# Will this change to a Trainium2 kernel pass its check?

The kernel runs 3 model parts in a row (gte, moonl, ernie) on the 8 cores of one Trainium2 chip. It is written with Tile and Bass and kept as a source tree under src/, which a build step joins into one file. The check builds it, runs it in the instruction-level simulator with the race detector on, and compares the outputs with a reference. The source before the change passes.

## The change

~~~diff
--- a/src/common/attention.py
+++ b/src/common/attention.py
@@ -27,6 +27,7 @@
             mix(n - 2)
         if i < len(ahead):
             score(ahead[i])
+        a.beside_pe(n)
     for n in (last - 1, last):
         pe.wait_ge(s.p, a.t0 + n + 1)
         mix(n)
@@ -48,6 +49,7 @@
             for out, cols in a.weights(h, i):
                 last = act.activation(out, a.bank_t(h, i)[:, cols], ACT.Exp, scale=a.scale)
             last.then_inc(s.p, 1)
+            a.beside_act(a.t * h + i)
 def dve(k, a):
     dve, s = k.nc.vector, k.s
     def maxima(n):
--- a/src/common/sems.py
+++ b/src/common/sems.py
@@ -7,7 +7,7 @@
     "zb", "nz", "ns", "nc", "nq", "ng", "nl", "nr", "nt", "no",
     "mtd", "op", "gt", "up", "ga", "hd", "dn", "pt", "su",
     "ro", "mt8", "mtp", "mtc", "lt", "la", "lx", "lz", "ltt", "rk", "rq", "qx", "lp", "kn", "ke", "qo_d", "qo_a", "ko", "rx", "y1", "y3",
-    "fh", "fg", "fa", "fd", "fp", "fs", "mz",
+    "fx", "fh", "fg", "fa", "fd", "fp", "fs", "mz",
     "kp", "kev_a", "kev_d", "ep", "er", "em", "ew", "en", "er3", "ex", "eh", "ed", "ef", "ey",
     "rwp", "rw", "rwa",
     "hi", "xa", "xx1", "xs1", "xps", "xp1_1", "xp1_2", "xp1_3", "l0", "xk", "xl", "xn", "xr", "xm", "xx2", "xp2_1", "xp2_2", "xp2_3", "l1", "l1b", "xf1", "xp3_1", "xp3_2", "xp3_3", "xo", "xh", "x2A", "xf", "sent",
--- a/src/ernie/attn.py
+++ b/src/ernie/attn.py
@@ -7,7 +7,6 @@
     return k.bank.f32(b, COLS * n).rearrange("p (t c) -> p t c", c=COLS)
 def pe(k):
     pe, e, s = k.nc.tensor, k.e, k.s
-    landed(k, pe, "vc")
     pe.wait_ge(s.er, 3)
     new = k.bank.f32(5, COLS)
     for j in range(SEQ):
@@ -32,6 +31,7 @@
     for t in range(NK):
         last = pe.matmul(k.bank.f32(4, COLS), k.c.ones[:], e.pT[:, t, :], start=t == 0, stop=t == NK - 1)
     last.then_inc(s.ep, 1)
+    landed(k, pe, "vc")
     for j in range(SEQ):
         k.fill(1)
         for t in range(NK):
--- a/src/ernie/keys.py
+++ b/src/ernie/keys.py
@@ -1,28 +1,29 @@
 from src.common.stream import landed
 GROUPS = [list(range(g, min(g + 4, 66))) for g in range(0, 66, 4)]
-EARLY, LATE = range(8), range(8, len(GROUPS))
-ON_DVE = (0, 2, 4, 6, 9, 12, 15)
+EARLY, BESIDE, LATE = range(5), range(5, 13), range(13, len(GROUPS))
+ON_DVE = (0, 2, 4, 13, 15)
 ON_ACT = tuple(g for g in range(len(GROUPS)) if g not in ON_DVE)
+HALF = 8
 def bank(k, g):
-    return k.bank.f32(((4, 5, 6, 7) if g in EARLY else (2, 3, 4, 7))[g % 4], 128 * len(GROUPS[g]))
-def copied(k, engine, g):
-    for sem, groups in ((k.s.kev_d, ON_DVE), (k.s.kev_a, ON_ACT)):
-        if g in groups:
-            engine.wait_ge(sem, groups.index(g) + 1)
-def gates(gate, s, part):
-    return [gate(sem, sum(g <= part[-1] for g in groups)) for sem, groups in ((s.kev_d, ON_DVE), (s.kev_a, ON_ACT))]
+    return k.bank.f32(3 if g in BESIDE else (4, 5, 6, 7)[g % 4] if g in EARLY else (2, 3, 4, 7)[g - LATE[0]], 128 * len(GROUPS[g]))
+def before(g):
+    return g - 1 if g in BESIDE[1:] else {EARLY[4]: EARLY[0], LATE[1]: BESIDE[-1]}.get(g)
+def gates(gate, s, n):
+    return [gate(sem, sum(g < n for g in groups)) for sem, groups in ((s.kev_d, ON_DVE), (s.kev_a, ON_ACT))]
 def pe(k, part):
     pe, e, s = k.nc.tensor, k.e, k.s
-    if part[0] == 0:
-        landed(k, pe, "kc")
-        pe.wait_ge(s.lx, 1)
-        pe.wait_ge(s.lz, 1)
-        pe.wait_ge(s.rw, 1)
-    if part[0] == LATE[0]:
-        landed(k, pe, "kc2")
     for g in part:
-        if g - 4 in (EARLY if g in EARLY else LATE):
-            copied(k, pe, g - 4)
+        if g == EARLY[0]:
+            landed(k, pe, "kc")
+            pe.wait_ge(s.lx, 1)
+            pe.wait_ge(s.lz, 1)
+            pe.wait_ge(s.rw, 1)
+        if g == HALF:
+            landed(k, pe, "kc2")
+        if before(g) is not None:
+            for sem, groups in ((s.kev_d, ON_DVE), (s.kev_a, ON_ACT)):
+                if before(g) in groups:
+                    pe.wait_ge(sem, groups.index(before(g)) + 1)
         for x, n in enumerate(GROUPS[g]):
             last = pe.matmul(bank(k, g)[:, 128 * x : 128 * x + 128], e.kc[:, n // 11, n % 11, :], k.c.id[:], start=True, stop=True)
         last.then_inc(s.kp, 1)
--- a/src/ernie/oproj.py
+++ b/src/ernie/oproj.py
@@ -16,7 +16,7 @@
             last = pe.matmul(out(k)[:, m, :], e.ewo[:, g, m * 128 : m * 128 + 128], e.emix[:, g::8], start=g == 0, stop=g == 7)
     last.then_inc(s.ep, 1)
     k.fill(48)
-    pe.wait_ge(s.nq, 7)
+    pe.wait_ge(s.nq, 8)
     for t in range(8):
         last = pe.matmul(k.bank.f32(5, 3), k.c.ones[:], e.esq2[:, t, :], start=t == 0, stop=t == 7)
     last.then_inc(s.ns, 1)
@@ -34,8 +34,8 @@
     act, e, s = k.nc.scalar, k.e, k.s
     act.wait_ge(s.ex, 3)
     act.activation(e.esq2[:], e.ex2[:], ACT.Square).then_inc(s.nq, 1)
-    act.wait_ge(s.ns, 10)
-    act_rstd(k, k.bank.f32(5, 3), 1024, k.c.eps[:, 1:2], 6, e.ers2[:])
+    act.wait_ge(s.ns, 11)
+    act_rstd(k, k.bank.f32(5, 3), 1024, k.c.eps[:, 1:2], 7, e.ers2[:])
 def dve(k):
     dve, e, s = k.nc.vector, k.e, k.s
     dve.wait_ge(s.ep, OUT)
@@ -47,8 +47,8 @@
     dve.wait_ge(s.ex, 3)
     dve.tensor_tensor(e.exg2[:], e.ex2[:], cast(col(k, "ernie_g_m"), 3), op=ALU.mult).then_inc(s.ng, 1)
     dve.tensor_copy(e.x2A[:, 0, :], e.ex2[:].rearrange("p t n -> p (t n)")).then_inc(s.ef, 1)
-    dve.wait_ge(s.ng, 7)
-    dve.wait_ge(s.nr, 7)
+    dve.wait_ge(s.ng, 8)
+    dve.wait_ge(s.nr, 8)
     dve.tensor_tensor(e.eh2[:], e.exg2[:], spread(e.ers2[:], 1, 8), op=ALU.mult).then_inc(s.no, 1)
 def dve_rows(k):
     dve, e, s = k.nc.vector, k.e, k.s
--- a/src/ernie/qkv.py
+++ b/src/ernie/qkv.py
@@ -7,11 +7,11 @@
     act, e, s = k.nc.scalar, k.e, k.s
     act.wait_ge(s.y3, 1)
     act.activation(e.esq[:], e.x6[:], ACT.Square).then_inc(s.nq, 1)
-    act.wait_ge(s.ns, 9)
-    act_rstd(k, k.bank.f32(7, 6), 1024, k.c.eps[:, 1:2], 5, e.ers[:])
+    act.wait_ge(s.ns, 10)
+    act_rstd(k, k.bank.f32(7, 6), 1024, k.c.eps[:, 1:2], 6, e.ers[:])
 def pe(k):
     pe, e, s = k.nc.tensor, k.e, k.s
-    pe.wait_ge(s.nq, 6)
+    pe.wait_ge(s.nq, 7)
     for t in range(8):
         last = pe.matmul(k.bank.f32(7, 6).rearrange("p (s n) -> p s n", s=2), k.c.ones[:], e.esq[:, :, t, :], start=t == 0, stop=t == 7)
     last.then_inc(s.ns, 1)
@@ -34,8 +34,8 @@
     dve, e, s = k.nc.vector, k.e, k.s
     dve.wait_ge(s.y3, 1)
     dve.tensor_tensor(e.exg[:], e.x6[:], spread(cast(col(k, "ernie_g_a"), 3), 1, 2), op=ALU.mult).then_inc(s.ng, 1)
-    dve.wait_ge(s.ng, 6)
-    dve.wait_ge(s.nr, 6)
+    dve.wait_ge(s.ng, 7)
+    dve.wait_ge(s.nr, 7)
     dve.tensor_tensor(e.eh6[:], e.exg[:], spread(e.ers[:].rearrange("p (s n) -> p s n", s=2), 2, 8), op=ALU.mult).then_inc(s.no, 1)
 def dve_turn(k):
     dve, e, s = k.nc.vector, k.e, k.s
--- a/src/gte/attn.py
+++ b/src/gte/attn.py
@@ -34,7 +34,8 @@
     def normal(h):
         return g.mix[:, :, 64 * h : 64 * h + 64], bank_v(h)[:, :, 0:64], bank_v(h)[:, :, 64], g.rc[:, h % 2, :]
     return SimpleNamespace(tiles=TILES, t=5, slots=2, m0=0, t0=0, h0=0, scores=scores, scores_t=scores_t, values=values, bank_m=bank_m, bank_t=bank_t,
-                           weights=lambda h, i: weights(g, h, i), scale=SCALE, mx=g.mx, diag=g.diag, normal=normal)
+                           weights=lambda h, i: weights(g, h, i), scale=SCALE, mx=g.mx, diag=g.diag, normal=normal,
+                           beside_pe=lambda n: None, beside_act=lambda n: None)
 def pe(k, a):
     k.nc.tensor.wait_ge(k.s.rp, 15)
     k.nc.tensor.wait_ge(k.s.vv, 3)
--- a/src/gte/oproj.py
+++ b/src/gte/oproj.py
@@ -11,7 +11,7 @@
     pe, g, s = k.nc.tensor, k.g, k.s
     landed(k, pe, "gwo")
     pe.wait_ge(s.pcd, 3)
-    warm.keep(k, 13, 5)
+    warm.keep(k, 6, 5)
     pe.wait_ge(s.xa, 2 * GOT)
     blocks = [(half, j) for half in range(2) for j in range(4)]
     for half, j in blocks:
@@ -32,7 +32,7 @@
     norms.ln_pe_mean(k, [(s.zb, 1, g.zb[:])], mean)
     warm.keep(k, 4, 5)
     norms.ln_pe_squares(k, 0, 0, g.sq[:], squares)
-    warm.keep(k, 13, 5)
+    warm.keep(k, 6, 5)
 def turned(k):
     return k.bank.bf(2, 480).rearrange("p (t n) -> p t n", t=6)
 def act(k):
--- a/src/gte/side.py
+++ b/src/gte/side.py
@@ -2,6 +2,7 @@
 from src.common.consts import col
 from src.common.exchange import GOT
 from src.common.isa import ALU
+from src.ernie import keys
 from src.gte.config import CFG, HIDDEN, SIDE
 COLS = 4 * SIDE
 RUN, PART, SUMS = 5, 4, 3
@@ -60,24 +61,25 @@
     k.nc.vector.wait_ge(k.s.su, SUMS + 3)
     norms.ln_dve_sum(k, k.g.x1F[:], received(k)[:, 2], k.g.zbS[:], k.g.zS[:])
 def sums(k):
-    return k.bank.f32(0, SIDE), k.bank.f32(0, SIDE, at=SIDE)
+    return k.bank.f32(2, SIDE), k.bank.f32(7, SIDE)
 def pe_mean(k):
-    k.nc.tensor.wait_ge(k.s.dg, 16)
+    k.nc.tensor.wait_ge(k.s.kev_a, len(keys.ON_ACT))
+    k.nc.tensor.wait_ge(k.s.kev_d, len(keys.ON_DVE))
     norms.ln_pe_mean(k, [(k.s.zb, 3, k.g.zbS[:])], sums(k)[0])
 def dve_center(k):
-    norms.ln_dve_center(k, 2, 1, k.g.zS[:], k.g.cS[:], sums(k)[0])
+    norms.ln_dve_center(k, 2, 3, k.g.zS[:], k.g.cS[:], sums(k)[0])
 def act_squares(k):
     norms.ln_act_squares(k, 2, k.g.cS[:], k.g.sqS[:])
 def pool_gain(k):
-    norms.ln_pool(k, 2, 1, k.g.cS[:], k.g.xgS[:], col(k, "gte_g_m"))
+    norms.ln_pool(k, 2, 3, k.g.cS[:], k.g.xgS[:], col(k, "gte_g_m"))
 def pe_squares(k):
-    norms.ln_pe_squares(k, 2, 1, k.g.sqS[:], sums(k)[1])
+    norms.ln_pe_squares(k, 2, 3, k.g.sqS[:], sums(k)[1])
 def act_rstd(k):
-    norms.ln_act_rstd(k, 2, 1, 768, k.g.rsS[:], sums(k)[1], k.c.eps[:, 0:1])
+    norms.ln_act_rstd(k, 2, 3, 768, k.g.rsS[:], sums(k)[1], k.c.eps[:, 0:1])
 def dve_out(k):
-    norms.ln_dve_out(k, 2, 1, k.g.cS[:], k.g.xgS[:], k.g.rsS[:], col(k, "gte_b_m"), ((k.g.y0S[:], slice(0, SIDE)),))
+    norms.ln_dve_out(k, 2, 3, k.g.cS[:], k.g.xgS[:], k.g.rsS[:], col(k, "gte_b_m"), ((k.g.y0S[:], slice(0, SIDE)),))
 def turned(k):
-    return k.bank.bf(6, 768, rows=(0, SIDE))
+    return k.bank.bf(3, 768, rows=(0, SIDE))
 def pe_rows(k):
     pe, s = k.nc.tensor, k.s
     pe.wait_ge(s.no, norms.Y0S)
--- a/src/moonl/attn.py
+++ b/src/moonl/attn.py
@@ -1,11 +1,12 @@
 from types import SimpleNamespace
 from src.common import attention, exchange
 from src.common.exchange import SENT
+from src.ernie import keys
 from src.moonl.config import BLOCKS, SCALE
 def describe(k):
     nc, m = k.nc, k.m
     def bank_m(n):
-        return k.bank.f32(n % 4, 128 * (n % 4 + 1))
+        return k.bank.f32(n % 3, 128 * (n % 4 + 1))
     def bank_t(h, b):
         return k.bank.f32(4 + b % 2, 512 - 128 * b)
     def scores(n):
@@ -30,8 +31,9 @@
         return last
     def normal(h):
         return m.mix[:, :, 64 * h : 64 * h + 64], bank_v(h)[:, :, 0:64], bank_v(h)[:, :, 64], m.mrc[:, h]
-    return SimpleNamespace(tiles=((0, 1, 2, 3), (4, 5, 6, 7)), t=4, slots=4, m0=8, t0=15, h0=3, scores=scores, scores_t=scores_t, values=values, bank_m=bank_m, bank_t=bank_t,
-                           weights=weights, scale=SCALE, mx=m.mmx, diag=m.mdiag, normal=normal)
+    return SimpleNamespace(tiles=((0, 1, 2, 3), (4, 5, 6, 7)), t=4, slots=3, m0=8, t0=15, h0=3, scores=scores, scores_t=scores_t, values=values, bank_m=bank_m, bank_t=bank_t,
+                           weights=weights, scale=SCALE, mx=m.mmx, diag=m.mdiag, normal=normal,
+                           beside_pe=lambda n: keys.pe(k, keys.BESIDE[n : n + 1]), beside_act=lambda n: keys.act(k, keys.BESIDE[n : n + 1]))
 def pe(k, a):
     pe, s = k.nc.tensor, k.s
     pe.wait_ge(s.ke, 2)
--- a/src/moonl/first.py
+++ b/src/moonl/first.py
@@ -1,10 +1,12 @@
 from src.common import exchange
+from src.common.consts import col
 from src.common.exchange import GOT
-from src.common.isa import ALU, BF, spread
-from src.common.norms import TABLES
+from src.common.isa import ALU, BF, cast, spread
+from src.common.norms import TABLES, rms_act, rms_pe
 from src.common.stream import landed
-from src.ernie import keys
+from src.gte import side
 from src.moonl.config import CFG, FIRST, HIDDEN
+from src.moonl.inp import x
 SLOT = (1, 0, 2, 3)
 OWN = SLOT.index(0)
 N = 8 * FIRST
@@ -17,14 +19,28 @@
     return k.bank.f32(6, 8 * COLS).rearrange("p (m b n) -> p b m n", m=8, b=len(SLOT))
 def columns(ap):
     return ap.rearrange("p (t n) -> p t n", t=8)
-def dve_copy(k):
-    k.nc.vector.tensor_copy(columns(residual(k)[:, OWN]), k.m.x2[:, :, 0:FIRST]).then_inc(k.s.fh, 1)
+def own(k):
+    return columns(residual(k)[:, OWN])
+def dve_residual(k, out):
+    dve = k.nc.vector
+    for a, b in ((0, 6), (6, 8)):
+        dve.tensor_tensor(own(k)[:, a:b], out[:, a:b, 0:FIRST], x(k, a, b - 1)[:, :, 0:FIRST], op=ALU.add).then_inc(k.s.fx, 1)
+def act_norm(k):
+    act, m, s = k.nc.scalar, k.m, k.s
+    act.wait_ge(s.fx, 2)
+    rms_act(k, 2, 1, own(k), columns(m.fsq[:]), m.frs[:], k.bank.f32(6, FIRST), 8, k.c.eps[:, 1:2])
+def pe_squares(k):
+    rms_pe(k, 2, 1, columns(k.m.fsq[:]), k.bank.f32(6, FIRST), range(8))
 def dve_norm(k):
-    m, s = k.m, k.s
-    k.nc.vector.tensor_tensor(normed(k)[:, OWN], m.xg2[:, :, 0:FIRST], spread(m.rs2[:, 0:FIRST], 1, 8), op=ALU.mult).then_inc(s.fh, 1)
+    dve, m, s = k.nc.vector, k.m, k.s
+    dve.wait_ge(s.fx, 2)
+    dve.tensor_tensor(columns(m.fxg[:]), own(k), cast(col(k, "moonl_g_m"), FIRST), op=ALU.mult).then_inc(s.ng, 1)
+    dve.wait_ge(s.ng, 4)
+    dve.wait_ge(s.nr, 4)
+    dve.tensor_tensor(normed(k)[:, OWN], columns(m.fxg[:]), spread(m.frs[:], 1, 8), op=ALU.mult).then_inc(s.fh, 1)
 def pool_send(k):
     m, s = k.m, k.s
-    k.nc.gpsimd.wait_ge(s.fh, 2)
+    k.nc.gpsimd.wait_ge(s.fh, 1)
     exchange.to_die(k, [(x, m.hF[:, SLOT.index(x)], m.hF[:, OWN], s.xf1) for x in range(1, 4)], s.sent)
 def pool_clear(k):
     k.nc.gpsimd.wait_ge(k.s.op, 1)
@@ -33,9 +49,7 @@
     pe, m, s = k.nc.tensor, k.m, k.s
     for name in ("mwg", "mwu", "mwd"):
         landed(k, pe, name)
-    pe.wait_ge(s.kev_a, len(keys.ON_ACT))
-    pe.wait_ge(s.kev_d, len(keys.ON_DVE))
-    pe.wait_ge(s.fh, 2)
+    pe.wait_ge(s.fh, 1)
     pe.wait_ge(s.xf1, 3 * GOT)
     for w, b in ((m.mwg, 4), (m.mwu, 5)):
         out = k.bank.f32(b, len(HIDDEN) * COLS).rearrange("p (f b n) -> p f b n", f=len(HIDDEN), b=len(SLOT))
@@ -43,6 +57,7 @@
             for t in range(8):
                 last = pe.matmul(out[:, f], w[:, t, first : first + 128], normed(k)[:, :, t, :], start=t == 0, stop=t == 7)
         last.then_inc(s.fg, 1)
+    side.pe_squares(k)
     pe.wait_ge(s.fa, 2)
     out = k.bank.f32(6, 8 * COLS).rearrange("p (m c) -> p m c", m=8)
     for f in range(len(HIDDEN)):
@@ -50,13 +65,16 @@
             last = pe.matmul(out[:, i], m.mwd[:, f, i * 128 : i * 128 + 128], m.fhid[:, f, :], start=f == 0 and i == 0, stop=f == len(HIDDEN) - 1 and i == 7)
         k.fill(1)
     last.then_inc(s.fd, 1)
-    k.fill(24)
+    k.fill(20)
+    side.pe_rows(k)
 def act(k):
     act, m, s = k.nc.scalar, k.m, k.s
     act.preload_act_table(CFG.FUNC)
+    side.act_squares(k)
     act.wait_ge(s.fg, 1)
     act.activation(m.fact[:], k.bank.f32(4, len(HIDDEN) * COLS), CFG.FUNC).then_inc(s.fa, 1)
     act.preload_act_table_set(TABLES)
+    side.act_rstd(k)
 def dve(k):
     dve, m, s = k.nc.vector, k.m, k.s
     dve.wait_ge(s.fg, 2)
@@ -68,6 +86,7 @@
         b = SLOT.index(x)
         dve.tensor_tensor(columns(m.fu[:, j]), columns(residual(k)[:, b]), down(k)[:, b], op=ALU.add).then_inc(s.fs, 1)
     flat = lambda ap: ap.rearrange("p j n -> p (j n)")
+    side.dve_out(k)
     for x in range(1, 4):
         dve.wait_ge(s.fs, x + 1)
         dve.wait_ge((s.xp3_1, s.xp3_2, s.xp3_3)[x - 1], 2 * GOT if x == 3 else GOT)
@@ -79,4 +98,5 @@
     two, three = SLOT.index(2), SLOT.index(3)
     exchange.to_die(k, [(1, m.frecv[:, 0], m.fpart[:, 0:2], s.xp3_1), (2, m.frecv[:, 1], m.fpart[:, two : three + 1], s.xp3_2),
                         (3, m.frecv[:, 2, 0], m.fpart[:, three], s.xp3_3), (3, m.frecv[:, 2, 1], m.fpart[:, two], s.xp3_3)], s.s_f2)
+    side.pool_rows(k)
 
--- a/src/moonl/oproj.py
+++ b/src/moonl/oproj.py
@@ -15,11 +15,7 @@
     landed(k, pe, "mwo")
     pe.wait_ge(s.dg, 16)
     pe.wait_ge(s.nm, 5)
-    keys.pe(k, keys.LATE[0:3])
-    side.pe_mean(k)
-    keys.pe(k, keys.LATE[3:6])
-    side.pe_squares(k)
-    keys.pe(k, keys.LATE[6:9])
+    keys.pe(k, keys.LATE)
     pe.wait_ge(s.xm, GOT)
     for r in range(8):
         last = pe.transpose(k.bank.bf(6, 512)[:, 64 * r : 64 * r + 64], m.mixR[:, r, :], k.c.id[:64, :64])
@@ -30,44 +26,34 @@
         for r in range(8):
             last = pe.matmul(out(k)[:, j, :], m.mwo[:, r, j * 128 : j * 128 + 128], m.mixT[:, r, :], start=r == 0, stop=r == 7)
     last.then_inc(s.op, 1)
-    warm.keep(k, 2, 5)
-    side.pe_rows(k)
-    rms_pe(k, 3, 1, m.sq2[:], k.bank.f32(1, 64), range(8))
-    warm.keep(k, 7, 5)
+    first.pe_squares(k)
+    rms_pe(k, 2, 2, m.sq2[:], k.bank.f32(1, 64), range(8))
+    side.pe_mean(k)
+    warm.keep(k, 4, 5)
 def act(k):
-    m = k.m
-    keys.act(k, keys.LATE[0:3])
-    side.act_squares(k)
-    keys.act(k, keys.LATE[3:6])
-    side.act_rstd(k)
-    keys.act(k, keys.LATE[6:9])
-    k.nc.scalar.wait_ge(k.s.mtd, 3)
-    k.nc.scalar.copy(m.mixT[:].rearrange("p r n -> p (r n)"), k.bank.bf(6, 512)).then_inc(k.s.mtd, 1)
-    k.nc.scalar.wait_ge(k.s.rx, 2)
-    rms_act(k, 3, 1, m.x2[:], m.sq2[:], m.rs2[:], k.bank.f32(1, 64), 8, k.c.eps[:, 1:2])
+    m, s = k.m, k.s
+    keys.act(k, keys.LATE)
+    k.nc.scalar.wait_ge(s.mtd, 3)
+    k.nc.scalar.copy(m.mixT[:].rearrange("p r n -> p (r n)"), k.bank.bf(6, 512)).then_inc(s.mtd, 1)
+    first.act_norm(k)
+    k.nc.scalar.wait_ge(s.rx, 2)
+    rms_act(k, 2, 2, m.x2[:], m.sq2[:], m.rs2[:], k.bank.f32(1, 64), 8, k.c.eps[:, 1:2])
 def dve(k):
     dve, m, s = k.nc.vector, k.m, k.s
+    keys.dve(k, keys.LATE)
     side.dve_total(k)
-    keys.dve(k, keys.LATE[0:3])
-    side.dve_center(k)
-    keys.dve(k, keys.LATE[3:6])
-    side.dve_out(k)
-    keys.dve(k, keys.LATE[6:9])
     dve.wait_ge(s.op, 2)
+    first.dve_residual(k, out(k))
     for a, b in ((0, 5), (6, 7)):
         dve.tensor_tensor(m.x2[:, a : b + 1], out(k)[:, a : b + 1], x(k, a, b), op=ALU.add).then_inc(s.rx, 1)
+    first.dve_norm(k)
     dve.wait_ge(s.rx, 2)
     dve.tensor_tensor(m.xg2[:], m.x2[:], cast(col(k, "moonl_g_m"), 64), op=ALU.mult).then_inc(s.ng, 1)
-    first.dve_copy(k)
-    dve.wait_ge(s.ng, 5)
-    dve.wait_ge(s.nr, 5)
-    first.dve_norm(k)
-    rms_dve(k, 3, 1, m.xg2[:], m.rs2[:], m.h2[:, 0])
-    side.dve_rows(k)
+    rms_dve(k, 2, 2, m.xg2[:], m.rs2[:], m.h2[:, 0])
+    side.dve_center(k)
 def pool(k):
+    first.pool_send(k)
     side.pool_gain(k)
-    first.pool_send(k)
     k.nc.gpsimd.wait_ge(k.s.no, H2)
     exchange.to_die(k, [(x, k.m.h2[:, x], k.m.h2[:, 0], k.s.xx2) for x in range(1, 4)], k.s.sent)
-    side.pool_rows(k)
 
--- a/src/moonl/plan.py
+++ b/src/moonl/plan.py
@@ -21,5 +21,6 @@
         **stack(ACT["mpart"][0], ACT["mrecv"][0], ("sq2", (P, 8, 64), BF)), **stack(ACT["mrecv"][0], ACT["y1T"][0], ("mixT", (P, 8, 64), BF))}
 FIRST = stack(BEYOND, BEYOND + 768 + 1536, ("hF", (P, 4, 36), F32), ("frecv", (P, 3, 2, 24), BF), ("fact", (P, 72), F32), ("fhid", (P, 6, 12), BF), ("fpart", (P, 4, 24), BF), ("fu", (P, 2, 24), F32))
 FIRST_END = FIRST["fu"][0] + 192
-PLAN = {**KEEP, **MLP, **OUT, **IN, **ATT, **ACT, **LATE, **FIRST}
+FIRST_NORM = stack(FIRST["fact"][0], FIRST["fhid"][0], ("fsq", (P, 24), BF), ("fxg", (P, 24), F32), ("frs", (P, 3), F32))
+PLAN = {**KEEP, **MLP, **OUT, **IN, **ATT, **ACT, **LATE, **FIRST, **FIRST_NORM}
 
--- a/src/schedule.py
+++ b/src/schedule.py
@@ -31,14 +31,14 @@
 from src.moonl import rows as m_rows
 def loads(k):
     s, gate = k.s, stream.gate
-    out_w, gate_up, keys, queries = m_loads.out_w(k), m_loads.gate_up_w(k), e_loads.keys(k), e_loads.queries(k)
+    out_w, gate_up, down_w, keys, queries = m_loads.out_w(k), m_loads.gate_up_w(k), m_loads.down_w(k), e_loads.keys(k), e_loads.queries(k)
     items = g_loads.own(k) + m_loads.queries(k)
     items += [gate(s.s_mix, 2 * SENT)] + m_loads.latent(k) + out_w[:1]
-    items += [gate(s.s_x1, 3 * SENT)] + out_w[1:] + gate_up[:4]
-    items += [gate(s.s_part, 3 * SENT), gate(s.gt, 4)] + gate_up[4:] + keys[:3]
-    items += [gate(s.s_lat, 4 * SENT), gate(s.up, 4)] + keys[3:] + [gate(s.mz, 1)] + m_loads.down_w(k) + e_loads.key_value_w(k)
-    items += [gate(s.s_mmix, SENT)] + e_keys.gates(gate, s, e_keys.EARLY) + queries[:2]
-    items += e_keys.gates(gate, s, e_keys.LATE) + queries[2:]
+    items += [gate(s.s_x1, 3 * SENT)] + out_w[1:] + gate_up[:6]
+    items += [gate(s.s_part, 3 * SENT), gate(s.gt, 4)] + gate_up[6:] + keys[:3] + [gate(s.mz, 1)] + down_w[:1]
+    items += [gate(s.s_lat, 4 * SENT), gate(s.up, 4)] + keys[3:] + down_w[1:] + e_loads.key_value_w(k)
+    items += e_keys.gates(gate, s, e_keys.HALF) + queries[:1]
+    items += [gate(s.s_mmix, SENT)] + queries[1:2] + e_keys.gates(gate, s, len(e_keys.GROUPS)) + queries[2:]
     last = [gate(s.vp, 4), gate(s.s_f2, 4 * SENT)] + e_loads.values(k) + e_loads.out_w(k)
     return items, last + e_loads.gate_w(k) + e_loads.up_w(k) + e_loads.down_w(k)
 def sp(k):
@@ -164,6 +164,7 @@
     m_oproj.dve(k)
     m_first.dve(k)
     e_qkv.dve(k)
+    g_side.dve_rows(k)
     m_mlp.dve_up(k, (0,))
     e_qkv.dve_turn(k)
     e_attn.dve(k)
~~~

## Review

The change moves ERNIE key transposes beside MoonL attention, moves part of the GTE side norm into src/moonl/first.py, renumbers norm counters and reorders loads. First question: in which order do the tensor, scalar and vector engines in src/schedule.py run these pieces, and what stands around keys, m_first, g_side and e_qkv on those engines?

~~~text
$ cat -n src/schedule.py | sed -n '107,186p'
107	    m_inp.pe(k)
108	    m_proj.pe(k)
109	    g_rows.pe(k)
110	    g_side.pe_down(k)
111	    e_keys.pe(k, e_keys.EARLY)
112	    m_lift.pe(k)
113	    m_attn.pe(k, k.ma)
114	    m_oproj.pe(k)
115	    k.fill.give(m_mlp.steps(k))
116	    m_first.pe(k)
117	    e_qkv.pe(k)
118	    e_attn.pe(k)
119	    e_oproj.pe(k)
120	    e_mlp.pe(k)
121	    m_rows.pe(k)
122	    e_mlp.finish_pe(k)
123	def act(k):
124	    consts.act_loads(k)
125	    k.nc.scalar.preload_act_table_set("natural_log_exp_and_others")
126	    g_turn.act(k)
127	    g_qkv.act(k)
128	    attention.act(k, k.ga)
129	    g_turn.act_own(k)
130	    g_oproj.act(k)
131	    g_mlp.act(k)
132	    m_inp.act(k)
133	    m_proj.act(k)
134	    g_side.act_parts(k)
135	    e_keys.act(k, e_keys.EARLY)
136	    m_lift.act(k)
137	    attention.act(k, k.ma)
138	    m_oproj.act(k)
139	    m_first.act(k)
140	    e_qkv.act(k)
141	    m_mlp.act_up(k, (0,))
142	    e_attn.act(k)
143	    m_mlp.act_up(k, (1, 2))
144	    e_oproj.act(k)
145	    m_mlp.act_parts(k, (0, 1, 2))
146	    e_mlp.act(k)
147	    m_rows.act(k)
148	    e_mlp.finish_act(k)
149	def dve(k):
150	    k.pid_dve = k.nc.vector.partition_id()
151	    g_turn.dve(k)
152	    g_qkv.dve(k)
153	    attention.dve(k, k.ga)
154	    params.dve(k)
155	    g_oproj.dve(k)
156	    g_mlp.dve(k)
157	    m_inp.dve(k)
158	    g_side.dve_hidden(k)
159	    m_proj.dve(k)
160	    g_rows.dve(k)
161	    e_keys.dve(k, e_keys.EARLY)
162	    m_lift.dve(k)
163	    attention.dve(k, k.ma)
164	    m_oproj.dve(k)
165	    m_first.dve(k)
166	    e_qkv.dve(k)
167	    m_mlp.dve_up(k, (0,))
168	    e_qkv.dve_turn(k)
169	    e_attn.dve(k)
170	    e_attn.dve_mix(k)
171	    m_mlp.dve_up(k, (1, 2))
172	    e_oproj.dve(k)
173	    e_oproj.dve_rows(k)
174	    m_mlp.dve_sum(k, (0, 1))
175	    e_oproj.dve_all(k)
176	    m_mlp.dve_sum(k, (2,))
177	    m_mlp.dve_last(k)
178	    e_mlp.dve(k)
179	    m_rows.dve(k)
180	    m_rows.dve_land(k)
181	    e_mlp.finish_dve(k)
182	def run(tc, ins, outs):
183	    nc = tc.nc
184	    k = SimpleNamespace(tc=tc, nc=nc, ins=ins, outs=outs, s=sems.make(tc), bank=arena.Banks(nc), tables=consts.tables(nc), fill=fill.Fill())
185	    k.c, k.g, k.m, k.e = (arena.place(nc, p) for p in (consts.PLAN, g_plan.PLAN, m_plan.PLAN, e_plan.PLAN))
186	    s = k.s
~~~

What waits and increments do the norm helpers in src/common/norms.py use for the arguments that the change renumbers, such as (2, 3) and (2, 1)?

~~~text
$ cat -n src/common/norms.py | sed -n '1,80p'
1	from src.common import warm
2	from src.common.isa import ACT, ALU, cast, spread
3	TABLES = "natural_log_exp_and_others"
4	X1M, X1S, X1, X1F, Y0, H, Y0S, H2, EH6, EH2 = range(1, 11)
5	def colsum(nc, out, ones, src, tiles, start=True, stop=True):
6	    for j, t in enumerate(tiles):
7	        last = nc.tensor.matmul(out, ones, src[:, t, :], start=start and j == 0, stop=stop and j == len(tiles) - 1)
8	    return last
9	def act_rstd(k, total, count, eps, n, rs):
10	    act, s = k.nc.scalar, k.s
11	    act.activation(rs, total, ACT.Ln, bias=eps, scale=1.0 / count).then_inc(s.nl, 1)
12	    act.wait_ge(s.nl, n + 1)
13	    act.activation(rs, rs, ACT.Exp, scale=-0.5).then_inc(s.nr, 1)
14	def ln_pe_mean(k, srcs, out):
15	    for j, (sem, count, view) in enumerate(srcs):
16	        k.nc.tensor.wait_ge(sem, count)
17	        last = colsum(k.nc, out, k.c.ones[:], view, range(view.shape[1]), j == 0, j == len(srcs) - 1)
18	    last.then_inc(k.s.ns, 1)
19	def ln_pe_squares(k, ln, rms, sq, out):
20	    k.nc.tensor.wait_ge(k.s.nq, ln + rms + 1)
21	    colsum(k.nc, out, k.c.ones[:], sq, range(sq.shape[1])).then_inc(k.s.ns, 1)
22	def ln_act_squares(k, ln, c, sq):
23	    k.nc.scalar.wait_ge(k.s.nc, ln + 1)
24	    k.nc.scalar.activation(sq, c, ACT.Square).then_inc(k.s.nq, 1)
25	def ln_act_rstd(k, ln, rms, count, rs, out, eps):
26	    k.nc.scalar.wait_ge(k.s.ns, 2 * ln + rms + 2)
27	    act_rstd(k, out, count, eps, ln + rms, rs)
28	def ln_pool(k, ln, rms, c, xg, gain):
29	    pool, s = k.nc.gpsimd, k.s
30	    pool.wait_ge(s.nc, ln + 1)
31	    pool.tensor_tensor(xg, c, cast(gain, c.shape[2]), op=ALU.mult).then_inc(s.ng, 1)
32	def ln_dve_sum(k, a, b, zb, z):
33	    k.nc.vector.tensor_tensor(zb, a, b, op=ALU.add).then_inc(k.s.zb, 1)
34	    k.nc.vector.tensor_tensor(z, a, b, op=ALU.add).then_inc(k.s.nz, 1)
35	def ln_dve_center(k, ln, rms, z, c, total):
36	    dve, s = k.nc.vector, k.s
37	    n = z.shape[1]
38	    dve.wait_ge(s.ns, 2 * ln + rms + 1)
39	    dve.wait_ge(s.nz, ln + 1)
40	    dve.scalar_tensor_tensor(c, spread(total, 1, n), -1.0 / (128 * n), z, op0=ALU.mult, op1=ALU.add).then_inc(s.nc, 1)
41	def ln_dve_out(k, ln, rms, c, xg, rs, bias, outs):
42	    dve, s = k.nc.vector, k.s
43	    dve.wait_ge(s.ng, ln + rms + 1)
44	    dve.wait_ge(s.nr, ln + rms + 1)
45	    dve.tensor_tensor(c, xg, spread(rs, 1, c.shape[1]), op=ALU.mult).then_inc(s.nt, 1)
46	    dve.wait_ge(s.nt, ln + 1)
47	    for out, cols in outs:
48	        dve.tensor_tensor(out, c[:, :, cols], cast(bias, out.shape[2]), op=ALU.add).then_inc(s.no, 1)
49	def rms_act(k, ln, rms, x, sq, rs, psum, tiles, eps):
50	    act, s = k.nc.scalar, k.s
51	    act.activation(sq, x, ACT.Square).then_inc(s.nq, 1)
52	    act.wait_ge(s.ns, 2 * ln + rms + 1)
53	    act_rstd(k, psum, 128 * tiles, eps, ln + rms, rs)
54	def rms_pe(k, ln, rms, sq, psum, tiles):
55	    nc, s = k.nc, k.s
56	    nc.tensor.wait_ge(s.nq, ln + rms + 1)
57	    colsum(nc, psum, k.c.ones[:], sq, tiles).then_inc(s.ns, 1)
58	def rms_dve(k, ln, rms, xg, rs, out):
59	    dve, s = k.nc.vector, k.s
60	    dve.wait_ge(s.ng, ln + rms + 1)
61	    dve.wait_ge(s.nr, ln + rms + 1)
62	    dve.tensor_tensor(out, xg, spread(rs, 1, xg.shape[1]), op=ALU.mult).then_inc(s.no, 1)
~~~

Norm waits are counts on shared semaphores; H2 now comes before Y0S on the vector engine while src/common/norms.py keeps Y0S 7 and H2 8. Which lines increment no and which wait on it across src?

~~~text
$ grep -rnE '\bs\.no\b|Y0S|norms\.(X1|Y0|H|E)|\bH2\b|EH6|EH2|no_' src
src/gte/side.py:19:    k.nc.tensor.wait_ge(k.s.no, norms.X1S)
src/gte/side.py:53:    pool.wait_ge(s.no, norms.X1F)
src/gte/side.py:83:    pe.wait_ge(s.no, norms.Y0S)
src/gte/mlp.py:15:    pe.wait_ge(s.no, norms.X1M)
src/gte/mlp.py:48:    dve.wait_ge(s.no, norms.X1)
src/gte/rows.py:4:    pe.wait_ge(s.no, norms.Y0)
src/gte/oproj.py:61:    for n, t, arrived, sent in ((norms.X1M, g.x1M, s.xx1, s.s_x1), (norms.X1S, g.x1S, s.xs1, s.sent)):
src/gte/oproj.py:62:        k.nc.gpsimd.wait_ge(s.no, n)
src/ernie/qkv.py:3:from src.common.norms import EH6, act_rstd
src/ernie/qkv.py:21:    pe.wait_ge(s.no, EH6)
src/ernie/qkv.py:39:    dve.tensor_tensor(e.eh6[:], e.exg[:], spread(e.ers[:].rearrange("p (s n) -> p s n", s=2), 2, 8), op=ALU.mult).then_inc(s.no, 1)
src/ernie/oproj.py:5:from src.common.norms import EH2, act_rstd
src/ernie/oproj.py:24:    pe.wait_ge(s.no, EH2)
src/ernie/oproj.py:52:    dve.tensor_tensor(e.eh2[:], e.exg2[:], spread(e.ers2[:], 1, 8), op=ALU.mult).then_inc(s.no, 1)
src/moonl/proj.py:11:    pe.wait_ge(s.no, H)
src/moonl/mlp.py:8:    pe.wait_ge(s.no, norms.H2)
src/moonl/inp.py:11:    k.nc.scalar.wait_ge(k.s.no, Y0)
src/moonl/inp.py:25:    dve.wait_ge(s.no, Y0)
src/moonl/oproj.py:5:from src.common.norms import H2, rms_act, rms_dve, rms_pe
src/moonl/oproj.py:70:    k.nc.gpsimd.wait_ge(k.s.no, H2)
src/common/norms.py:4:X1M, X1S, X1, X1F, Y0, H, Y0S, H2, EH6, EH2 = range(1, 11)
src/common/norms.py:48:        dve.tensor_tensor(out, c[:, :, cols], cast(bias, out.shape[2]), op=ALU.add).then_inc(s.no, 1)
src/common/norms.py:62:    dve.tensor_tensor(out, xg, spread(rs, 1, xg.shape[1]), op=ALU.mult).then_inc(s.no, 1)
~~~

The same hazard needs the tail of src/gte/side.py. What do pe_rows, dve_rows and pool_rows wait on and touch?

~~~text
$ cat -n src/gte/side.py | sed -n '79,110p'
79	def turned(k):
80	    return k.bank.bf(6, 768, rows=(0, SIDE))
81	def pe_rows(k):
82	    pe, s = k.nc.tensor, k.s
83	    pe.wait_ge(s.no, norms.Y0S)
84	    for t in range(6):
85	        last = pe.transpose(turned(k)[:, t * 128 : t * 128 + 128], k.g.y0S[:, t, :], k.c.id[:])
86	    last.then_inc(s.rwp, 1)
87	def dve_rows(k):
88	    dve, g, s = k.nc.vector, k.g, k.s
89	    dve.wait_ge(s.rwp, 2)
90	    dve.tensor_copy(g.rows[64:80], turned(k)).then_inc(s.rw, 1)
91	    dve.wait_ge(s.rw, 2)
92	    dve.tensor_copy(g.land0[:, 0, :], g.rows[:]).then_inc(s.rw, 1)
93	def pool_rows(k):
94	    k.nc.gpsimd.wait_ge(k.s.rw, 2)
95	    exchange.to_first(k, [k.g.land0[64:80, r, :] for r in range(8)], k.g.rows[64:80], k.s.l0)
~~~

What does src/moonl/first.py do on each engine before the change, and what stands between its down projection and its final waits?

~~~text
$ cat -n src/moonl/first.py | sed -n '1,80p'
1	from src.common import exchange
2	from src.common.exchange import GOT
3	from src.common.isa import ALU, BF, spread
4	from src.common.norms import TABLES
5	from src.common.stream import landed
6	from src.ernie import keys
7	from src.moonl.config import CFG, FIRST, HIDDEN
8	SLOT = (1, 0, 2, 3)
9	OWN = SLOT.index(0)
10	N = 8 * FIRST
11	COLS = len(SLOT) * FIRST
12	def normed(k):
13	    return k.m.hF[:, :, 0 : N // 2].bitcast(BF).rearrange("p b (t n) -> p b t n", t=8)
14	def residual(k):
15	    return k.m.hF[:, :, N // 2 : N // 2 + N]
16	def down(k):
17	    return k.bank.f32(6, 8 * COLS).rearrange("p (m b n) -> p b m n", m=8, b=len(SLOT))
18	def columns(ap):
19	    return ap.rearrange("p (t n) -> p t n", t=8)
20	def dve_copy(k):
21	    k.nc.vector.tensor_copy(columns(residual(k)[:, OWN]), k.m.x2[:, :, 0:FIRST]).then_inc(k.s.fh, 1)
22	def dve_norm(k):
23	    m, s = k.m, k.s
24	    k.nc.vector.tensor_tensor(normed(k)[:, OWN], m.xg2[:, :, 0:FIRST], spread(m.rs2[:, 0:FIRST], 1, 8), op=ALU.mult).then_inc(s.fh, 1)
25	def pool_send(k):
26	    m, s = k.m, k.s
27	    k.nc.gpsimd.wait_ge(s.fh, 2)
28	    exchange.to_die(k, [(x, m.hF[:, SLOT.index(x)], m.hF[:, OWN], s.xf1) for x in range(1, 4)], s.sent)
29	def pool_clear(k):
30	    k.nc.gpsimd.wait_ge(k.s.op, 1)
31	    k.nc.gpsimd.memset(k.m.mwd[:, 5], 0.0).then_inc(k.s.mz, 1)
32	def pe(k):
33	    pe, m, s = k.nc.tensor, k.m, k.s
34	    for name in ("mwg", "mwu", "mwd"):
35	        landed(k, pe, name)
36	    pe.wait_ge(s.kev_a, len(keys.ON_ACT))
37	    pe.wait_ge(s.kev_d, len(keys.ON_DVE))
38	    pe.wait_ge(s.fh, 2)
39	    pe.wait_ge(s.xf1, 3 * GOT)
40	    for w, b in ((m.mwg, 4), (m.mwu, 5)):
41	        out = k.bank.f32(b, len(HIDDEN) * COLS).rearrange("p (f b n) -> p f b n", f=len(HIDDEN), b=len(SLOT))
42	        for f, first in enumerate(HIDDEN):
43	            for t in range(8):
44	                last = pe.matmul(out[:, f], w[:, t, first : first + 128], normed(k)[:, :, t, :], start=t == 0, stop=t == 7)
45	        last.then_inc(s.fg, 1)
46	    pe.wait_ge(s.fa, 2)
47	    out = k.bank.f32(6, 8 * COLS).rearrange("p (m c) -> p m c", m=8)
48	    for f in range(len(HIDDEN)):
49	        for i in range(8):
50	            last = pe.matmul(out[:, i], m.mwd[:, f, i * 128 : i * 128 + 128], m.fhid[:, f, :], start=f == 0 and i == 0, stop=f == len(HIDDEN) - 1 and i == 7)
51	        k.fill(1)
52	    last.then_inc(s.fd, 1)
53	    k.fill(24)
54	def act(k):
55	    act, m, s = k.nc.scalar, k.m, k.s
56	    act.preload_act_table(CFG.FUNC)
57	    act.wait_ge(s.fg, 1)
58	    act.activation(m.fact[:], k.bank.f32(4, len(HIDDEN) * COLS), CFG.FUNC).then_inc(s.fa, 1)
59	    act.preload_act_table_set(TABLES)
60	def dve(k):
61	    dve, m, s = k.nc.vector, k.m, k.s
62	    dve.wait_ge(s.fg, 2)
63	    dve.wait_ge(s.fa, 1)
64	    dve.tensor_tensor(m.fhid[:].rearrange("p f c -> p (f c)"), m.fact[:], k.bank.f32(5, len(HIDDEN) * COLS), op=ALU.mult).then_inc(s.fa, 1)
65	    dve.wait_ge(s.fd, 1)
66	    dve.tensor_copy(m.fpart[:].rearrange("p b (m n) -> p b m n", m=8), down(k)).then_inc(s.fp, 1)
67	    for j, x in enumerate((0, 1)):
68	        b = SLOT.index(x)
69	        dve.tensor_tensor(columns(m.fu[:, j]), columns(residual(k)[:, b]), down(k)[:, b], op=ALU.add).then_inc(s.fs, 1)
70	    flat = lambda ap: ap.rearrange("p j n -> p (j n)")
71	    for x in range(1, 4):
72	        dve.wait_ge(s.fs, x + 1)
73	        dve.wait_ge((s.xp3_1, s.xp3_2, s.xp3_3)[x - 1], 2 * GOT if x == 3 else GOT)
74	        out = k.e.x6[:].rearrange("p j t n -> p (j t n)") if x == 3 else flat(m.fu[:])
75	        dve.tensor_tensor(out, flat(m.fu[:]), flat(m.frecv[:, x - 1]), op=ALU.add).then_inc(s.y3 if x == 3 else s.fs, 1)
76	def pool(k):
77	    m, s = k.m, k.s
78	    k.nc.gpsimd.wait_ge(s.fp, 1)
79	    two, three = SLOT.index(2), SLOT.index(3)
80	    exchange.to_die(k, [(1, m.frecv[:, 0], m.fpart[:, 0:2], s.xp3_1), (2, m.frecv[:, 1], m.fpart[:, two : three + 1], s.xp3_2),
~~~

Counts of no: src/common/norms.py lines 48 and 62 and two ERNIE lines increment it; in the change h2 becomes the seventh and y0S the eighth, if the earlier six stand. Hazards: side.pe_rows line 83 could pass on h2; src/moonl/mlp.py line 8 waits for H2 inside fill. Where does that wait fall in the steps?

~~~text
$ cat -n src/moonl/mlp.py | sed -n '1,50p'
1	from src.common import exchange, mlp, norms
2	from src.common.exchange import GOT
3	from src.common.isa import ALU
4	from src.moonl.config import CFG
5	G0, D0, P0, U0 = 4, 5, 4, 6
6	def steps(k):
7	    pe, m, s = k.nc.tensor, k.m, k.s
8	    pe.wait_ge(s.no, norms.H2)
9	    pe.wait_ge(s.xx2, 3 * GOT)
10	    for g in range(len(CFG.GROUPS)):
11	        yield from mlp.up_steps(k, CFG, m.h2[:], m.mwg, m.mwu, g, G0)
12	    yield from mlp.down_steps(k, CFG, m.mhid, m.mwd, G0)
13	def act_up(k, groups, back=True):
14	    k.nc.scalar.preload_act_table(CFG.FUNC)
15	    for g in groups:
16	        mlp.up_act(k, CFG, k.m.mact, g, G0)
17	    if back:
18	        k.nc.scalar.preload_act_table_set(norms.TABLES)
19	def act_parts(k, runs):
20	    for j in runs:
21	        mlp.part_act(k, CFG, k.m.mpart, j, D0)
22	def dve_up(k, groups):
23	    for g in groups:
24	        mlp.up_dve(k, CFG, k.m.mact, k.m.mhid, g, G0)
25	def dve_sum(k, runs):
26	    m, s = k.m, k.s
27	    mlp.sum_dve(k, CFG, m.x2[:].rearrange("p t n -> p (t n)"), m.mrecv, m.mu[:], (s.xp2_1, s.xp2_2, s.xp2_3), D0, U0, runs)
28	def dve_last(k):
29	    dve, m, s = k.nc.vector, k.m, k.s
30	    x = CFG.ORDER[2]
31	    dve.wait_ge(s.su, U0 + 3)
32	    dve.wait_ge((s.xp2_1, s.xp2_2, s.xp2_3)[x - 1], GOT)
33	    dve.tensor_tensor(m.y1T[:].rearrange("p t n -> p (t n)"), m.mu[:], m.mrecv[:, x - 1], op=ALU.add).then_inc(s.y1, 1)
34	def pool(k, runs):
35	    m, s = k.m, k.s
36	    for j in runs:
37	        x = CFG.ORDER[j]
38	        k.nc.gpsimd.wait_ge(s.pt, P0 + j + 1)
39	        exchange.to_die(k, [(x, m.mrecv[:, x - 1], m.mpart[:, x - 1], (s.xp2_1, s.xp2_2, s.xp2_3)[x - 1])], s.s_mpart)
~~~

The filling order decides whether the tensor engine waits for H2 before fd. What do fill.give and fill do with the steps, and how many steps does each call run?

~~~text
$ grep -rnE '.*' src/common/fill.py
1:def run(steps):
2:    for _ in steps:
3:        pass
4:def some(steps, n):
5:    for _ in range(n):
6:        next(steps)
7:class Fill:
8:    def __init__(self):
9:        self.give(iter(()))
10:    def give(self, steps):
11:        self.steps, self.taken = steps, 0
12:    def __call__(self, n):
13:        for _ in range(n):
14:            self.taken += next(self.steps, self) is not self
15:    def beat(self, i, every):
16:        self(i % every == every - 1)
17:    def to(self, n):
18:        self(n - self.taken)
19:    def rest(self):
20:        run(self.steps)
~~~

The count on no depends on how many norm outputs come before h2. Which lines call ln_dve_out, rms_dve, rms_pe or rms_act, and with what arguments?

~~~text
$ grep -rnE '(ln_dve_out|rms_dve|rms_pe|rms_act|ln_pe_squares|ln_act_squares|ln_pe_mean|ln_dve_center|ln_pool|ln_dve_sum)\(' src
src/gte/side.py:61:    norms.ln_dve_sum(k, k.g.x1F[:], received(k)[:, 2], k.g.zbS[:], k.g.zS[:])
src/gte/side.py:66:    norms.ln_pe_mean(k, [(k.s.zb, 3, k.g.zbS[:])], sums(k)[0])
src/gte/side.py:68:    norms.ln_dve_center(k, 2, 1, k.g.zS[:], k.g.cS[:], sums(k)[0])
src/gte/side.py:70:    norms.ln_act_squares(k, 2, k.g.cS[:], k.g.sqS[:])
src/gte/side.py:72:    norms.ln_pool(k, 2, 1, k.g.cS[:], k.g.xgS[:], col(k, "gte_g_m"))
src/gte/side.py:74:    norms.ln_pe_squares(k, 2, 1, k.g.sqS[:], sums(k)[1])
src/gte/side.py:78:    norms.ln_dve_out(k, 2, 1, k.g.cS[:], k.g.xgS[:], k.g.rsS[:], col(k, "gte_b_m"), ((k.g.y0S[:], slice(0, SIDE)),))
src/gte/mlp.py:27:    norms.ln_pe_mean(k, [(s.zb, 2, tiles(g.vb[:])), (s.xp1_3, GOT, tiles(g.psum[:, 2]))], mean[:, 0:MAIN])
src/gte/mlp.py:29:    norms.ln_pe_squares(k, 1, 0, g.sq[:, :, 0:MAIN], squares[:, 0:MAIN])
src/gte/mlp.py:42:    norms.ln_act_squares(k, 1, g.c[:, :, 0:MAIN], g.sq[:, :, 0:MAIN])
src/gte/mlp.py:54:    norms.ln_dve_center(k, 1, 0, z, c, sums(k, 0)[0][:, 0:MAIN])
src/gte/mlp.py:55:    norms.ln_dve_out(k, 1, 0, c, xg, g.rs[:, 0:MAIN], col(k, "gte_b_m"), ((g.y0M[:], slice(0, MAIN)),))
src/gte/mlp.py:61:    norms.ln_pool(k, 1, 0, g.c[:, :, 0:MAIN], g.xg[:, :, 0:MAIN], col(k, "gte_g_m"))
src/gte/oproj.py:32:    norms.ln_pe_mean(k, [(s.zb, 1, g.zb[:])], mean)
src/gte/oproj.py:34:    norms.ln_pe_squares(k, 0, 0, g.sq[:], squares)
src/gte/oproj.py:48:    norms.ln_act_squares(k, 0, g.c[:], g.sq[:])
src/gte/oproj.py:54:    norms.ln_dve_sum(k, out(k), g.xoT[:], g.zb[:], g.z[:])
src/gte/oproj.py:55:    norms.ln_dve_center(k, 0, 0, g.z[:], g.c[:], sums(k, 1)[0])
src/gte/oproj.py:57:    norms.ln_dve_out(k, 0, 0, g.c[:], g.xg[:], g.rs[:], col(k, "gte_b_a"), ((g.x1M[:, 0], main), (g.x1S[:, 0], side), (g.x1[:], main), (g.x1F[:], side)))
src/gte/oproj.py:60:    norms.ln_pool(k, 0, 0, g.c[:], g.xg[:], col(k, "gte_g_a"))
src/moonl/inp.py:12:    rms_act(k, 2, 0, x(k, 0, 5), m.msq[:], m.mrs[:], k.bank.f32(0, 64), 8, k.c.eps[:, 1:2])
src/moonl/inp.py:20:    rms_pe(k, 2, 0, m.msq[:], k.bank.f32(0, 64), TILES)
src/moonl/inp.py:30:    rms_dve(k, 2, 0, m.mxg[:], m.mrs[:], m.h[:])
src/moonl/oproj.py:35:    rms_pe(k, 3, 1, m.sq2[:], k.bank.f32(1, 64), range(8))
src/moonl/oproj.py:47:    rms_act(k, 3, 1, m.x2[:], m.sq2[:], m.rs2[:], k.bank.f32(1, 64), 8, k.c.eps[:, 1:2])
src/moonl/oproj.py:65:    rms_dve(k, 3, 1, m.xg2[:], m.rs2[:], m.h2[:, 0])
src/common/norms.py:14:def ln_pe_mean(k, srcs, out):
src/common/norms.py:19:def ln_pe_squares(k, ln, rms, sq, out):
src/common/norms.py:22:def ln_act_squares(k, ln, c, sq):
src/common/norms.py:28:def ln_pool(k, ln, rms, c, xg, gain):
src/common/norms.py:32:def ln_dve_sum(k, a, b, zb, z):
src/common/norms.py:35:def ln_dve_center(k, ln, rms, z, c, total):
src/common/norms.py:41:def ln_dve_out(k, ln, rms, c, xg, rs, bias, outs):
src/common/norms.py:49:def rms_act(k, ln, rms, x, sq, rs, psum, tiles, eps):
src/common/norms.py:54:def rms_pe(k, ln, rms, sq, psum, tiles):
src/common/norms.py:58:def rms_dve(k, ln, rms, xg, rs, out):
~~~

The first step of src/moonl/mlp.py waits for H2 at line 8, and src/common/fill.py runs it on the first fill. Open beside the counters: where src/moonl/plan.py places the norm tiles. Which offsets do they use, and which names stand at the same bytes?

~~~text
$ cat -n src/moonl/plan.py | sed -n '1,30p'
1	from src.common.arena import ACTS, BEYOND, END, KB, LAND, LAND_END, W1, W2, W3, stack
2	from src.common.isa import BF, F32, P
3	KEEP = stack(LAND + 16 * KB, LAND_END, ("land1", (64, 4, 1024), BF), ("land1b", (64, 4, 1024), BF), ("latA", (P, 8, 2, 64), BF), ("krA", (96, 8, 64), BF), ("qA", (96, 8, 128), BF))
4	MLP = {**stack(W1, W2, ("mwd", (P, 6, 1024), BF)), **stack(W2, W3, ("mwg", (P, 8, 704), BF), ("mwu", (P, 8, 704), BF))}
5	OUT = stack(W3 + 34 * KB, END, ("mwo", (P, 8, 1024), BF))
6	IN = stack(W3, W3 + 34 * KB, ("wq9", (P, 9, 12, 128), BF), ("wkv", (P, 8, 288), BF), ("lift", (P, 2, 2, 128), BF), ("tab", (64, 2, 16), BF), ("tab8", (64, 2, 8, 16), BF))
7	BASE = ACTS + 1152 + 768 + 1536
8	ATT = stack(
9	    BASE, BEYOND,
10	    ("msq", (P, 6, 64), BF), ("mxg", (P, 8, 64), F32), ("mrs", (P, 64), F32), ("h", (P, 8, 64), BF), ("csT", (P, 2, 64), BF), ("qn", (P, 8, 64), BF), ("qr", (P, 2, 2, 64), BF),
11	    ("mt", (P, 4, 2, 64), F32), ("kt", (64, 4, 16), F32), ("ss", (64, 1), F32), ("junk", (64, 256), BF), ("lat", (64, 256), BF), ("kr", (64, 32), BF), ("latT", (P, 2, 64), BF),
12	    ("krT", (96, 64), BF), ("latP", (P, 2, 512), BF), ("mq", (P, 2, 512), BF), ("mk", (P, 2, 512), BF), ("mv", (P, 4, 2, 65), BF), ("mpT", (P, 2, 4, 512), BF),
13	    ("mdiag", (P, 8, 128), BF), ("mmx", (P, 8), F32), ("mrc", (P, 2, 4), F32), ("mix", (P, 4, 128), BF),
14	)
15	ACT = stack(
16	    BASE, BEYOND,
17	    ("mixR", (64, 8, 128), BF), ("x2", (P, 8, 64), F32), ("xg2", (P, 8, 64), F32), ("rs2", (P, 64), F32), ("h2", (P, 4, 8, 64), BF),
18	    ("mact", (P, 2, 512), F32), ("mhid", (P, 6, 256), BF), ("mpart", (P, 3, 512), BF), ("mrecv", (P, 3, 512), BF), ("y1T", (P, 8, 64), BF),
19	)
20	LATE = {**stack(ACT["xg2"][0], ACT["rs2"][0], ("mu", (P, 512), F32)), **stack(ACT["mact"][0], ACT["mhid"][0], ("mrows", (64, 1024), BF)),
21	        **stack(ACT["mpart"][0], ACT["mrecv"][0], ("sq2", (P, 8, 64), BF)), **stack(ACT["mrecv"][0], ACT["y1T"][0], ("mixT", (P, 8, 64), BF))}
22	FIRST = stack(BEYOND, BEYOND + 768 + 1536, ("hF", (P, 4, 36), F32), ("frecv", (P, 3, 2, 24), BF), ("fact", (P, 72), F32), ("fhid", (P, 6, 12), BF), ("fpart", (P, 4, 24), BF), ("fu", (P, 2, 24), F32))
23	FIRST_END = FIRST["fu"][0] + 192
24	PLAN = {**KEEP, **MLP, **OUT, **IN, **ATT, **ACT, **LATE, **FIRST}
~~~

Open beside the memory: a fill ahead of src/moonl/first.py could move the H2 wait. Which lines call fill in src?

~~~text
$ grep -rnE 'fill\(|fill\.|semaphore|len\(NAMES' src
src/gte/mlp.py:20:        fill.run(mlp.up_steps(k, CFG, g.x1M[:], g.wg, g.wu, j, 0))
src/gte/mlp.py:22:    fill.some(down, 3 * 36)
src/gte/mlp.py:24:    fill.run(down)
src/gte/qkv.py:84:def pool_fill(k):
src/ernie/attn.py:18:            k.fill(1)
src/ernie/attn.py:22:    k.fill(6)
src/ernie/attn.py:25:    k.fill(4)
src/ernie/attn.py:30:    k.fill(5)
src/ernie/attn.py:36:        k.fill(1)
src/ernie/attn.py:40:    k.fill.to(96)
src/ernie/qkv.py:18:    k.fill(6)
src/ernie/qkv.py:27:            k.fill.beat(t, 5)
src/ernie/qkv.py:29:    k.fill(3)
src/ernie/qkv.py:32:    k.fill(2)
src/ernie/oproj.py:18:    k.fill(48)
src/ernie/oproj.py:23:    k.fill(24)
src/ernie/oproj.py:28:    k.fill.rest()
src/moonl/first.py:51:        k.fill(1)
src/moonl/first.py:53:    k.fill(24)
src/schedule.py:60:    g_qkv.pool_fill(k)
src/schedule.py:115:    k.fill.give(m_mlp.steps(k))
src/schedule.py:184:    k = SimpleNamespace(tc=tc, nc=nc, ins=ins, outs=outs, s=sems.make(tc), bank=arena.Banks(nc), tables=consts.tables(nc), fill=fill.Fill())
src/common/sems.py:18:    s = SimpleNamespace(**{n: tc.alloc_semaphore(n) for n in NAMES})
src/common/sems.py:19:    s.ring = [tc.alloc_semaphore(f"ring{i}") for i in range(RING)]
~~~

The first step waits for no at H2 before its first matmul; line 51 of src/moonl/first.py runs it inside the down loop. Open: the length of HIDDEN in src/moonl/first.py. What do HIDDEN, FIRST and CFG.GROUPS hold in src/moonl/config.py?

~~~text
$ cat -n src/moonl/config.py | sed -n '1,30p'
1	from types import SimpleNamespace
2	from src.common.isa import ACT
3	KT, TOK = 8, 64
4	HIDDEN = [128 * f for f in range(5)] + [576]
5	GROUPS = [(0, 1), (2, 3), (4, 5)]
6	FIRST = 3
7	FUNC = ACT.Silu
8	SCALE = 0.132680694
9	BLOCKS = 4
10	CFG = SimpleNamespace(KT=KT, TOK=TOK, TILES=HIDDEN, GROUPS=GROUPS, FUNC=FUNC, DOWN=0, ORDER=(1, 3, 2, 0))
~~~

The last result shows six entries in HIDDEN and FIRST 3. The wait for H2 inside the down loop weighs most. What does the check report?

## Verdict

1. The change moves side.dve_out behind h2 on the vector engine, into m_first.dve after its wait on fd. src/common/norms.py line 4 is unchanged: Y0S 7, H2 8.
2. Increments of no before h2 and y0S: four in src/gte/oproj.py line 57, one in src/gte/mlp.py line 55, one in src/moonl/inp.py line 30. Before, y0S was the seventh and h2 the eighth; now h2 is the seventh and y0S the eighth.
3. src/schedule.py line 115 gives the MoonL steps to fill. The first fill after it is src/moonl/first.py line 51, inside the down loop; it runs src/moonl/mlp.py line 8, a tensor wait for no at 8. HIDDEN has six entries, so five groups of matmuls and the fd increment stand behind that wait.
4. The vector engine waits for fd before side.dve_out, which gives the eighth no. Each engine waits for the other: deadlock. Before, both increments preceded m_first on the vector engine.
5. Also wrong, but behind that stop: side.pe_rows waits for 7, which h2 meets before y0S is written.
6. Closed: the contents of the three FIRST_NORM tiles come to 156 bytes, those of fact to 288. The ns, nq and ng order fits the new arguments.

Forecast: deadlock.

## The check

~~~text
tile_stack_gte_moonl_ernie.py: 46 modules, 2100 lines
E   concourse.bass_interp.DeadlockException: Deadlock detected!
Core 7 deadlocked waiting for Sem229 (s_f2), sem=0 is_ge 64 in I-449
Core 7 deadlocked waiting for Sem138 (no), sem=7 is_ge 8 in I-3931
Core 7 deadlocked waiting for Sem173 (fd), sem=0 is_ge 1 in I-10618
Core 7 deadlocked waiting for Sem138 (no), sem=7 is_ge 8 in I-9304
Core 7 deadlocked waiting for Sem168 (y3), sem=0 is_ge 1 in I-10328
(cores stuck: [0, 1, 2, 3, 4, 5, 6, 7]; every core's waits and its program are in check.log)
1 failed
~~~

## Finding the cause

The run stopped on no at 7 against 8 and fd at 0, as the lines of src/common/norms.py and src/moonl/first.py imply. After a swap of Y0S and H2, bank 3 must be read by dve_rows before fills reach it. How many steps does src/ernie/qkv.py fill, and where?

~~~text
$ cat -n src/ernie/qkv.py | sed -n '1,60p'
1	from src.common.consts import col
2	from src.common.isa import ACT, ALU, cast, spread
3	from src.common.norms import EH6, act_rstd
4	from src.common.stream import landed
5	from src.ernie.config import PROJ, SWAP
6	def act(k):
7	    act, e, s = k.nc.scalar, k.e, k.s
8	    act.wait_ge(s.y3, 1)
9	    act.activation(e.esq[:], e.x6[:], ACT.Square).then_inc(s.nq, 1)
10	    act.wait_ge(s.ns, 10)
11	    act_rstd(k, k.bank.f32(7, 6), 1024, k.c.eps[:, 1:2], 6, e.ers[:])
12	def pe(k):
13	    pe, e, s = k.nc.tensor, k.e, k.s
14	    pe.wait_ge(s.nq, 7)
15	    for t in range(8):
16	        last = pe.matmul(k.bank.f32(7, 6).rearrange("p (s n) -> p s n", s=2), k.c.ones[:], e.esq[:, :, t, :], start=t == 0, stop=t == 7)
17	    last.then_inc(s.ns, 1)
18	    k.fill(6)
19	    for name in ("ewk", "ewv", "ewq"):
20	        landed(k, pe, name)
21	    pe.wait_ge(s.no, EH6)
22	    ps = k.bank.f32(4, 60).rearrange("p (j s n) -> p j s n", j=10, s=2)
23	    for j in range(10):
24	        w, first = ((e.ewq, 128 * j), (e.ewk, 0), (e.ewv, 0))[max(0, j - 7)]
25	        for t in range(8):
26	            last = pe.matmul(ps[:, j], w[:, t, first : first + 128], e.eh6[:, :, t, :], start=t == 0, stop=t == 7)
27	            k.fill.beat(t, 5)
28	    last.then_inc(s.ep, 1)
29	    k.fill(3)
30	    pe.wait_ge(s.er, 1)
31	    pe.matmul(k.bank.f32(5, 54), k.c.swap_f[:], e.qk[:, 0:9].rearrange("p j n -> p (j n)"), start=True, stop=True).then_inc(s.ep, 1)
32	    k.fill(2)
33	def dve(k):
34	    dve, e, s = k.nc.vector, k.e, k.s
35	    dve.wait_ge(s.y3, 1)
36	    dve.tensor_tensor(e.exg[:], e.x6[:], spread(cast(col(k, "ernie_g_a"), 3), 1, 2), op=ALU.mult).then_inc(s.ng, 1)
37	    dve.wait_ge(s.ng, 7)
38	    dve.wait_ge(s.nr, 7)
39	    dve.tensor_tensor(e.eh6[:], e.exg[:], spread(e.ers[:].rearrange("p (s n) -> p s n", s=2), 2, 8), op=ALU.mult).then_inc(s.no, 1)
40	def dve_turn(k):
41	    dve, e, s = k.nc.vector, k.e, k.s
42	    dve.wait_ge(s.ep, PROJ)
43	    dve.tensor_copy(e.qk[:].rearrange("p j n -> p (j n)"), k.bank.f32(4, 60)).then_inc(s.er, 1)
44	    dve.wait_ge(s.er, 1)
45	    dve.tensor_scalar(e.et[:], e.qk[:, 0:9], k.c.ecs[:, 0:1], None, op0=ALU.mult).then_inc(s.er, 1)
46	    dve.wait_ge(s.er, 2)
47	    dve.wait_ge(s.ep, SWAP)
48	    dve.scalar_tensor_tensor(e.eq6[:].rearrange("p j n -> p (j n)"), k.bank.f32(5, 54), k.c.ecs[:, 1:2], e.et[:].rearrange("p j n -> p (j n)"), op0=ALU.mult, op1=ALU.add).then_inc(s.er, 1)
~~~

Which waits in src/ernie/attn.py order its tensor engine after the vector engine, and where do its fills stand?

~~~text
$ cat -n src/ernie/attn.py | sed -n '1,50p'
1	from src.common.isa import ACT, ALU, AX, spread
2	from src.common.stream import landed
3	from src.ernie.config import COLS, LESS, MAXIMA, MIXED, NEW_LESS, NK, SCALE, SCORES, SEQ, SPLIT, SUMS
4	PARTS = ((6, 0, SPLIT), (7, SPLIT, NK - SPLIT))
5	def bank(k, part):
6	    b, _, n = PARTS[part]
7	    return k.bank.f32(b, COLS * n).rearrange("p (t c) -> p t c", c=COLS)
8	def pe(k):
9	    pe, e, s = k.nc.tensor, k.e, k.s
10	    pe.wait_ge(s.er, 3)
11	    new = k.bank.f32(5, COLS)
12	    for j in range(SEQ):
13	        q = e.eq6[:, 0:8, j]
14	        pe.matmul(new[:, 8 * j : 8 * j + 8], e.eq6[:, 8, j : j + 1].to_broadcast([128, 128]), q, start=j == 0, stop=j == SEQ - 1)
15	    for part, (_, first, n) in enumerate(PARTS):
16	        for t in range(n):
17	            k.fill(1)
18	            for j in range(SEQ):
19	                last = pe.matmul(bank(k, part)[:, t, 8 * j : 8 * j + 8], e.kT[:, 11 * j + first + t, :], e.eq6[:, 0:8, j], start=t == 0 and j == 0, stop=t == n - 1 and j == SEQ - 1)
20	        last.then_inc(s.ep, 1)
21	    k.fill(6)
22	    pe.wait_ge(s.em, 4)
23	    pe.transpose(k.bank.f32(4, 128, rows=(0, COLS)), e.m1[:], k.c.id_f[:]).then_inc(s.ep, 1)
24	    k.fill(4)
25	    pe.wait_ge(s.em, 6)
26	    for part, (_, _, n) in enumerate(PARTS):
27	        pe.matmul(bank(k, part), k.c.ones[:COLS, :], spread(e.dg[:], 1, n), start=False, stop=True, skip_group_check=True).then_inc(s.ep, 1)
28	    pe.matmul(new, k.c.ones[:COLS, :], e.dg[:], start=False, stop=True, skip_group_check=True).then_inc(s.ep, 1)
29	    k.fill(5)
30	    pe.wait_ge(s.ew, 2)
31	    for t in range(NK):
32	        last = pe.matmul(k.bank.f32(4, COLS), k.c.ones[:], e.pT[:, t, :], start=t == 0, stop=t == NK - 1)
33	    last.then_inc(s.ep, 1)
34	    landed(k, pe, "vc")
35	    for j in range(SEQ):
36	        k.fill(1)
37	        for t in range(NK):
38	            last = pe.matmul(k.bank.f32(6, COLS)[:, 8 * j : 8 * j + 8], e.vc[:, j, t, :], e.pT[:, t, 8 * j : 8 * j + 8], start=t == 0, stop=t == NK - 1)
39	    last.then_inc(s.ep, 1)
40	    k.fill.to(96)
41	def act(k):
42	    act, e, s = k.nc.scalar, k.e, k.s
43	    for part, (_, first, n) in enumerate(PARTS):
44	        act.wait_ge(s.ep, LESS[part])
45	        act.activation(e.pT[:, first : first + n, :], bank(k, part), ACT.Exp, scale=SCALE).then_inc(s.ew, 1)
46	    act.wait_ge(s.ep, NEW_LESS)
47	    act.activation(e.pn[:], k.bank.f32(5, COLS), ACT.Exp, scale=SCALE).then_inc(s.ew, 1)
48	def dve(k):
49	    dve, e, s = k.nc.vector, k.e, k.s
50	    for part, dst in enumerate((e.m1, e.m2)):
~~~

Which lines of src use the counts of rw and rwp, which side.dve_rows and side.pe_rows now raise later in the order?

~~~text
$ grep -rnE '\bs\.(rw|rwp|l0)\b' src
src/gte/side.py:88:    last.then_inc(s.rwp, 1)
src/gte/side.py:91:    dve.wait_ge(s.rwp, 2)
src/gte/side.py:92:    dve.tensor_copy(g.rows[64:80], turned(k)).then_inc(s.rw, 1)
src/gte/side.py:93:    dve.wait_ge(s.rw, 2)
src/gte/side.py:94:    dve.tensor_copy(g.land0[:, 0, :], g.rows[:]).then_inc(s.rw, 1)
src/gte/side.py:96:    k.nc.gpsimd.wait_ge(k.s.rw, 2)
src/gte/side.py:97:    exchange.to_first(k, [k.g.land0[64:80, r, :] for r in range(8)], k.g.rows[64:80], k.s.l0)
src/gte/rows.py:7:    last.then_inc(s.rwp, 1)
src/gte/rows.py:10:    dve.wait_ge(s.rwp, 1)
src/gte/rows.py:11:    dve.tensor_copy(g.rows[0:64], k.bank.bf(7, 768, rows=(0, 64))).then_inc(s.rw, 1)
src/gte/rows.py:13:    k.nc.gpsimd.wait_ge(k.s.rw, 1)
src/gte/rows.py:14:    exchange.to_first(k, [k.g.land0[0:64, r, :] for r in range(8)], k.g.rows[0:64], k.s.l0)
src/ernie/mlp.py:59:        last.then_inc(s.rwp, 1)
src/ernie/mlp.py:66:    dve.wait_ge(s.rwp, 5)
src/ernie/mlp.py:70:    act.wait_ge(s.rwp, 6)
src/ernie/keys.py:20:            pe.wait_ge(s.rw, 1)
src/moonl/rows.py:15:        last.then_inc(s.rwp, 1)
src/moonl/rows.py:17:    k.nc.scalar.wait_ge(k.s.rwp, 4)
src/moonl/rows.py:20:    k.nc.vector.wait_ge(k.s.rwp, 3)
src/moonl/rows.py:21:    k.nc.vector.tensor_copy(k.m.mrows[:, 0:512], half(k, 0)).then_inc(k.s.rw, 1)
src/moonl/rows.py:24:    dve.wait_ge(s.rw, 4)
src/moonl/rows.py:26:    dve.tensor_copy(landing(k, 0), m.mrows[:]).then_inc(s.rw, 1)
src/moonl/rows.py:28:    k.nc.gpsimd.wait_ge(k.s.rw, 4)
src/moonl/rows.py:33:    pool.wait_ge(s.rw, 5)
src/schedule.py:54:    nc.sync.wait_ge(s.rw, 3)
src/schedule.py:55:    nc.sync.wait_ge(s.l0, 2 * FIRST_GOT)
~~~

The fills before the er wait at src/ernie/attn.py line 10 are 26 in src/moonl/first.py, then 6, 10 beats, 3 and 2 in src/ernie/qkv.py: 47. Group 1 reaches bank 3 after 48 steps, so dve_rows keeps its place. The rwp count of side.pe_rows stays 2, and the rw counts of side.dve_rows stay 2 and 3. Does exchanging the two names let the check pass?

The message names no at 7 below 8 and fd at 0 below 1 on core 7, and lists all 8 cores as stuck. src/common/norms.py line 4 numbers Y0S 7 and H2 8, which fitted an order in which side.dve_out came before rms_dve in m_oproj.dve. The change moved side.dve_out into m_first.dve, after the wait on fd, so h2 is the seventh increment and y0S the eighth. The first fill in the down loop of src/moonl/first.py runs line 8 of src/moonl/mlp.py, a tensor wait for 8, before the fd increment. The vector engine waits for fd before it can give the eighth, and pool also waits for 8 before it sends h2. The moved side.dve_out call set it off, with the numbering left as it was.

~~~diff
--- a/src/common/norms.py
+++ b/src/common/norms.py
@@ -1,7 +1,7 @@
 from src.common import warm
 from src.common.isa import ACT, ALU, cast, spread
 TABLES = "natural_log_exp_and_others"
-X1M, X1S, X1, X1F, Y0, H, Y0S, H2, EH6, EH2 = range(1, 11)
+X1M, X1S, X1, X1F, Y0, H, H2, Y0S, EH6, EH2 = range(1, 11)
 def colsum(nc, out, ones, src, tiles, start=True, stop=True):
     for j, t in enumerate(tiles):
         last = nc.tensor.matmul(out, ones, src[:, t, :], start=start and j == 0, stop=stop and j == len(tiles) - 1)
~~~

With H2 at 7 and Y0S at 8, pool sends h2 and the tensor engine passes its fill before fd; side.pe_rows then waits until y0S is written. The kernel likely passes the check, with outputs equal to the reference within tolerance.

~~~text
tile_stack_gte_moonl_ernie.py: 46 modules, 2100 lines
Relative error of output 0 in the simulator: 3.686e-03
Relative error of output 1 in the simulator: 6.474e-03
Relative error of output 2 in the simulator: 8.267e-03
1 passed
~~~

## Why

The change moved side.dve_out from m_oproj.dve into m_first.dve, behind the vector engine's wait on fd, so h2 became the seventh increment of no and y0S the eighth. In src/common/norms.py, Y0S stayed 7 and H2 stayed 8. The first fill in the down loop of src/moonl/first.py runs the tensor engine's wait for H2 from src/moonl/mlp.py, ahead of the increment of fd. The eighth no thus stood behind fd, and fd behind the eighth no. The run deadlocked with no at 7 against 8 and fd at 0 against 1; with only H2 and Y0S exchanged, it passed. In the source before and in the version that passed, the numbers of H2 and Y0S matched the order in which the vector engine raised no; in the version that deadlocked they did not.

Read before the verdict: src/schedule.py:107-186, src/common/norms.py:1-80, src/gte/side.py:79-110, src/moonl/first.py:1-80, src/moonl/mlp.py:1-50, src/moonl/plan.py:1-30, src/moonl/config.py:1-30.
